# Will this change to a Trainium2 kernel pass its check?

The kernel runs 3 model parts in a row (sdxl, openelm, qwen317) on the 8 cores of one Trainium2 chip. It is written with Tile and Bass and kept as a source tree under src/, which a build step joins into one file. The check builds it, runs it in the instruction-level simulator with the race detector on, and compares the outputs with a reference. The source before the change passes.

## The change

~~~diff
--- a/src/common/exchange.py
+++ b/src/common/exchange.py
@@ -1,27 +1,23 @@
 from contextlib import contextmanager
-from src.common.order import section
 from src.common.peers import arms, route
 ALL = [list(range(8))]
-def after(k, name):
-    with section(k, "after_" + name) as s:
-        s.pool.did(s.pool.eng.keepalive_nop([s.pool.eng.lower_ap(k.t[name][:])]))
-        s.finished(s.pool, name)
+def issue(cc, recv, sends, acquire, block=False):
+    inc = 0
+    for dst, src, kind, pattern, sizes in sends:
+        inc += cc.remote_dma_broadcast_einops(dst, src, remote_sem=recv, sizes=sizes or None, **{kind: pattern})
+    cc.wait_inc(recv, inc, acquire=acquire, block_collective=block)
 def send(k, sends, acquire, block=False):
     with k.tc.collective(replica_groups=ALL, shared_outs=acquire, sems=1) as cc:
-        (recv,) = cc.sems
-        inc = 0
-        for dst, src, kind, pattern, sizes in sends:
-            inc += cc.remote_dma_broadcast_einops(dst, src, remote_sem=recv, sizes=sizes or None, **{kind: pattern})
-        cc.wait_inc(recv, inc, acquire=acquire, block_collective=block)
+        issue(cc, *cc.sems, sends, acquire, block)
+def send_groups(k, groups):
+    with k.tc.collective(replica_groups=ALL, shared_outs=[ap for _, acquire in groups for ap in acquire], sems=len(groups)) as cc:
+        for recv, (sends, acquire) in zip(cc.sems, groups):
+            issue(cc, recv, sends, acquire)
 @contextmanager
-def around(k, sends, acquire, stream=None):
-    with k.tc.collective(replica_groups=ALL, shared_outs=acquire, sems=1, stream=stream) as cc:
-        (recv,) = cc.sems
+def around(k, sends, acquire):
+    with k.tc.collective(replica_groups=ALL, shared_outs=acquire, sems=1) as cc:
         yield
-        inc = 0
-        for dst, src, kind, pattern, sizes in sends:
-            inc += cc.remote_dma_broadcast_einops(dst, src, remote_sem=recv, sizes=sizes or None, **{kind: pattern})
-        cc.wait_inc(recv, inc, acquire=acquire)
+        issue(cc, *cc.sems, sends, acquire)
 def all_gather(k, pairs, block=False, apart=False):
     if apart:
         with k.tc.collective(replica_groups=ALL, shared_outs=[dst for dst, _ in pairs], sems=len(pairs)) as cc:
--- a/src/schedule.py
+++ b/src/schedule.py
@@ -16,7 +16,7 @@
     stream = plan(k)
     with k.tc.manual_schedule():
         stream.go("x", "qkv")
-        stream.go("mem", "wo", "wcq")
+        stream.go("ckv", "wo", "wcq")
         setup.load_first(k)
         with section(k, "constants") as s:
             consts.make(s)
@@ -25,8 +25,7 @@
         setup.load(k)
         attn.run(k)
         attn.exchange(k)
-        with cross_kv.exchange(k):
-            cross_kv.run(k)
+        cross_kv.run(k)
         stream.go("wco", "gate", "up", hold=["opR", "ckR", "cvR"])
         rows.run(k)
         ffn.gather(k)
--- a/src/sdxl/attn.py
+++ b/src/sdxl/attn.py
@@ -1,9 +1,10 @@
 from src.common.arena import BF16
 from src.common.consts import make_pairs
-from src.common.exchange import scatter_sums
+from src.common.exchange import send_groups, sums_to_owners
 from src.common.order import section
 from src.common.softmax import divide, exponentials, minus_max
 from src.common.warm import warm
+from src.sdxl import cross_kv
 from src.sdxl.config import SLOTS
 class Heads:
     def __init__(self, s):
@@ -72,33 +73,35 @@
 def run(k):
     with section(k, "attn") as s:
         make_pairs(s)
-        heads = Heads(s)
+        heads, source = Heads(s), cross_kv.Products(s)
         heads.scores(0)
         heads.scores(1)
         warm(s, 8, "attn")
         heads.normalize(0)
         for u in range(2, 10):
             heads.scores(u)
-            warm(s, 1 + u % 2, "attn")
+            if u < 4:
+                warm(s, 1 + u % 2, "attn")
+            source.go(0 if u < 4 else 2 if u == 6 else 4)
             heads.normalize(u - 1)
             heads.turn(u - 2)
             if u == 6:
                 heads.mix(0)
         heads.normalize(9)
+        put = source.take()
         heads.turn(8)
         heads.mix(1)
         heads.turn(9)
-        s.pe.wait(s.act, heads.exp[9])
-        s.pe.wait(s.act, heads.mixes[1])
+        s.pe.wait(s.act, max(put, heads.exp[9], heads.mixes[1]))
         heads.project(0, (0, 1))
         heads.mix(2)
         heads.project(1, (0, 1))
         heads.project(0, (2,))
         heads.project(1, (2,))
-        s.finished(s.pe, "qT", "kTo", "kTr", "vo", "vr", "P", "PT", "ident", "mixS", "s_wo")
+        s.finished(s.pe, "qT", "kTo", "kTr", "vo", "vr", "P", "PT", "ident", "mixS", "s_wo", "memT", "s_wckv")
         s.finished(s.act, "P", "PT", "mixS", "st2", *k.pair)
         s.finished(s.dve, "P", "PT", "st2", *k.pair)
 def exchange(k):
     t = k.t
-    scatter_sums(k, t["opR"], [t["opS0"], t["opS1"]], 2)
+    send_groups(k, [(sums_to_owners(t["opR"], [t["opS0"], t["opS1"]], 2), [t["opR"][:]]), cross_kv.sends(k)])
 
--- a/src/sdxl/cross.py
+++ b/src/sdxl/cross.py
@@ -4,8 +4,9 @@
 from src.common.warm import warm
 from src.sdxl.config import KT, SCALE
 GROUPS = ((0, 4), (4, 4), (8, 2))
-def turn_keys(s):
+def turn_keys(s, free):
     t, pe, act = s.k.t, s.pe, s.act
+    pe.wait(s.dve, free)
     ck = t["ckR"][:].rearrange("p r f -> p (r f)")
     for a, n, bank in ((0, 8, 0), (8, 2, 1)):
         view = t.bank("cross", "keys_turned", bank).bitcast(BF16).rearrange("p (k n) -> p k n", k=8)
@@ -13,18 +14,16 @@
             inst = pe.eng.transpose(view[:, i, :], ck[:, 128 * (a + i):128 * (a + i) + 128], t["ident"][:, :])
         n_ = pe.did(inst)
         act.take(pe, n_, t["ckT"][:, a:a + n, :], view[:, 0:n, :])
-def queries(s, n, free):
+def queries(s, n):
     t, pe, act, dve = s.k.t, s.pe, s.act, s.dve
     p = t.pair_of("cross", "queries")
     pe.wait(dve, n)
-    pe.wait(act)
     n = project(s, p, lambda i: t["h2T"][:, i, :], lambda i: t["s_wcq"][:, i, :], range(KT))
     s.ready(pe, n, t["s_wcq"])
     cq = halves(t["cq"][:])
     a = act.take(pe, n, cq[:, 0, :], p[:, 0, 0:320], SCALE)
     d = dve.take(pe, n, cq[:, 1, :], p[:, 1, 0:320], SCALE)
     ps = t.bank("cross", "queries_turned").bitcast(BF16)[:, 0:640].rearrange("p (j n) -> p j n", j=5)
-    pe.wait(dve, free)
     pe.wait(act, a)
     for j in range(5):
         if j == 2:
--- a/src/sdxl/cross_kv.py
+++ b/src/sdxl/cross_kv.py
@@ -1,50 +1,44 @@
-from contextlib import contextmanager
 from src.common.arena import BF16
-from src.common.exchange import after, around
 from src.common.fold import add_row, halves
 from src.common.order import section
 from src.sdxl.config import CKV, KT_MEM
+RUN = 4
+def turn(s, half):
+    t, n = s.k.t, KT_MEM // 2
+    ps = t.bank("ln1", "mem", half).bitcast(BF16).rearrange("p (k n) -> p k n", k=n)
+    for i in range(n):
+        g, j = divmod(n * half + i, RUN)
+        first = 128 * RUN * g + j
+        inst = s.pe.eng.transpose(ps[:, i, :], t["mem"][:, first:128 * RUN * (g + 1):RUN], t["ident"][:, :])
+    m = s.pe.did(inst)
+    return lambda: s.act.take(s.pe, m, t["memT"][:, n * half:n * half + n, :], ps)
+class Products:
+    def __init__(self, s):
+        self.s, self.i = s, 0
+        self.ps = s.k.t.bank("attn", "product")[:, 0:2 * CKV]
+    def go(self, n):
+        s, t = self.s, self.s.k.t
+        for kk in range(self.i, min(self.i + n, KT_MEM)):
+            inst = s.pe.eng.matmul(self.ps.rearrange("p (a n) -> p a n", a=2), t["memT"][:, kk, :], t["s_wckv"][:, :, kk, :], start=kk == 0, stop=kk == KT_MEM - 1)
+            if kk == KT_MEM - 1:
+                self.made = s.pe.did(inst)
+        self.i += n
+    def take(self):
+        n = self.s.act.take(self.s.pe, self.made, self.s.k.t["ckvS"][:, :], self.ps)
+        self.s.ready(self.s.act, n, self.s.k.t["ckvS"])
+        return n
 def spread(s, i, pair):
     n, lane = add_row(s, pair, s.k.t["rows6"][:, 2 + i, :], alone=True), (s.dve, s.act)[i % 2]
-    lane.wait(s.pe, n)
-    out, src = halves(s.k.t["norm4"][:, i, :]), pair[:, :, 0:320]
-    return lane, lane.did(lane.eng.tensor_copy(out, src) if lane is s.dve else lane.eng.copy(out, src))
+    return lane, lane.take(s.pe, n, halves(s.k.t["norm4"][:, i, :]), pair[:, :, 0:320])
 def run(k):
     t = k.t
-    with section(k, "cross_kv") as s:
-        pe, act, dve = s.pe, s.act, s.dve
-        spread(s, 0, t.pair_of("cross_kv", "rows", 0))
-        spread(s, 1, t.pair_of("cross_kv", "rows", 1))
-        put = []
-        for half in range(2):
-            ps = t.bank("cross_kv", "mem", half).bitcast(BF16).rearrange("p (k n) -> p k n", k=8)
-            for i in range(8):
-                kk = 8 * half + i
-                inst = pe.eng.transpose(ps[:, i, :], t["mem"][:, 128 * kk:128 * kk + 128], t["ident"][:, :])
-            n = pe.did(inst)
-            lane, out = (act, dve)[half], t["memT"][:, 8 * half:8 * half + 8, :]
-            lane.wait(pe, n)
-            put.append((lane, lane.did(lane.eng.tensor_copy(out, ps) if half else lane.eng.copy(out, ps))))
-        free = spread(s, 2, t.pair_of("cross_kv", "rows2", 0))
-        pe.wait(*put[0])
-        pe.wait(*put[1])
-        spread(s, 3, t.pair_of("cross_kv", "rows2", 1))
-        pe.wait(*free)
-        product = t.bank("cross_kv", "product")[:, 0:2 * CKV]
-        ps = product.rearrange("p (a n) -> p a n", a=2)
-        for kk in range(KT_MEM):
-            pe.wait(*put[kk // 8])
-            inst = pe.eng.matmul(ps, t["memT"][:, kk, :], t["s_wckv"][:, :, kk, :], start=kk == 0, stop=kk == KT_MEM - 1)
-        act.wait(pe, pe.did(inst))
-        act.copy(t["ckvS"][:, :], product)
-        s.finished(pe, t["mem"], t["memT"], t["s_wckv"], t["ident"], t["rows6"], t["lanes2"])
-        s.finished(act, t["memT"], t["ckvS"], t["norm4"], k.pair[1], k.pair[2], k.pair[3])
-        s.finished(dve, t["memT"], t["norm4"], k.pair[0], k.pair[2], k.pair[3])
-@contextmanager
-def exchange(k):
+    with section(k, "spread_rows") as s:
+        for i in range(4):
+            spread(s, i, t.pair_of("cross_kv", "rows", i))
+        s.finished(s.pe, "rows6", "lanes2")
+        s.finished(s.act, "norm4", *k.pair)
+        s.finished(s.dve, "norm4", *k.pair)
+def sends(k):
     t = k.t
-    sends = [(t[dst][:], t["ckvS"][:, CKV * i:CKV * i + CKV], "repeat", "R p f -> S p R f", {}) for i, dst in enumerate(("ckR", "cvR"))]
-    with around(k, sends, [t["ckR"][:], t["cvR"][:]], stream="source"):
-        yield
-        after(k, "s_wcq")
+    return [(t[dst][:], t["ckvS"][:, CKV * i:CKV * i + CKV], "repeat", "R p f -> S p R f", {}) for i, dst in enumerate(("ckR", "cvR"))], [t["ckR"][:], t["cvR"][:]]
 
--- a/src/sdxl/ln1.py
+++ b/src/sdxl/ln1.py
@@ -2,6 +2,7 @@
 from src.common.consts import turn_vectors, vec
 from src.common.kernel import Act, Alu
 from src.common.warm import warm
+from src.sdxl import cross_kv
 from src.sdxl.config import EPS
 def stats(s, x, st, bn):
     dve = s.dve
@@ -39,9 +40,13 @@
     t, st, dve = s.k.t, s.k.t["st1"], s.dve
     s.act.eng.preload_act_table_set("natural_log_exp_and_others")
     copy = turn_vectors(s, 0, t.bank("ln1", "vectors"))
-    warm(s, 10, "ln1")
-    found = [rstd(s, st[:, 4 * j:4 * j + 4], stats(s, t[f"x{j}"], st[:, 4 * j:4 * j + 4], st[:, 8 + 24 * j:32 + 24 * j].rearrange("p (a b) -> p a b", b=6)))
-             for j in range(2)]
+    warm(s, 5, "ln1")
+    put_mem = cross_kv.turn(s, 0)
+    found = []
+    for j in range(2):
+        found.append(rstd(s, st[:, 4 * j:4 * j + 4], stats(s, t[f"x{j}"], st[:, 4 * j:4 * j + 4], st[:, 8 + 24 * j:32 + 24 * j].rearrange("p (a b) -> p a b", b=6))))
+        if j == 0:
+            put_mem()
     normed = []
     for j in range(2):
         dve.wait(s.act, found[j])
@@ -50,5 +55,7 @@
     copied = copy()
     dve.wait(dve, copied)
     s.act.wait(dve, copied)
-    return turn(s, normed)
+    ready = turn(s, normed)
+    cross_kv.turn(s, 1)()
+    return ready
 
--- a/src/sdxl/loads.py
+++ b/src/sdxl/loads.py
@@ -1,14 +1,17 @@
 import concourse.bass as bass
 from src.common.stream import runs, tiles
+from src.sdxl.config import KT_MEM
+from src.sdxl.cross_kv import RUN
 def loads(k):
     t, ins = k.t, k.ins
     half, x = k.pid % 2, ins["sdxl_x"]
     out = {"x": []}
     for j in range(2):
         out["x"].append((t[f"x{j}"], t[f"x{j}"][:, :], x[bass.ds(half * 256 + 128 * j, 128), :]))
+    out["x"] += [(t["mem"], t["mem"][:, a:a + 1024], ins["sdxl_mem"][:, a:a + 1024]) for a in (0, 1024)]
     out["qkv"] = [(t["s_w" + n], t["s_w" + n][:].rearrange("p (g j) n -> p g j n", j=2), runs(ins["sdxl_w_" + n], 5, 2)) for n in "kvq"]
-    out["mem"] = [(t["mem"], t["mem"][:], ins["sdxl_mem"][:, :])]
-    out["mem"] += [(t["s_wckv"], t["s_wckv"][:, i], tiles(ins[n])) for i, n in enumerate(("sdxl_w_ck", "sdxl_w_cv"))]
+    out["ckv"] = [(t["s_wckv"], t["s_wckv"][:, i].rearrange("p (g j) n -> p g j n", j=RUN), runs(ins[n], KT_MEM // RUN, RUN))
+                  for i, n in enumerate(("sdxl_w_ck", "sdxl_w_cv"))]
     wo, dst = ins["sdxl_w_o"], t["s_wo"]
     out["wo"] = [(dst, dst[:, 0:2, :], tiles(wo[0:256, :])), (dst, dst[0:64, 2, :], wo[256:320, :])]
     for n in ("cq", "co"):
--- a/src/sdxl/plan.py
+++ b/src/sdxl/plan.py
@@ -1,13 +1,13 @@
 from src.common.arena import F32, BF16
 BANKS = {
-    "ln1": [("turned", (0, 1, 2), ()), ("vectors", (7,), ()), ("spare", (6,), ())],
+    "ln1": [("turned", (0, 1, 2), ()), ("vectors", (7,), ()), ("spare", (6,), ()), ("mem", (5, 3), ())],
     "qkv": [("spare", (6,), ()), ("k", (4, 5, 6), ("spare",)), ("v", (7, 0), ()), ("q", (1, 2, 3), ())],
-    "attn": [("scores", (0, 1), ()), ("turned", (2, 3), ()), ("mixed", (4, 5, 6), ()), ("spare", (7,), ()),
-             ("out0", (0, 1, 7), ("scores", "spare")), ("out1", (3, 4, 5), ("turned", "mixed"))],
-    "cross_kv": [("rows", (0, 1, 2, 3), ()), ("mem", (6, 7), ()), ("rows2", (4, 5, 6, 7), ("mem",)), ("product", (4,), ("rows2",))],
+    "attn": [("scores", (0, 1), ()), ("turned", (2, 3), ()), ("mixed", (4, 5, 4), ()), ("spare", (7,), ()), ("product", (6,), ()),
+             ("out0", (0, 1, 7), ("scores", "spare")), ("out1", (3, 5, 6), ("turned", "mixed", "product"))],
+    "cross_kv": [("rows", tuple(range(8)), ())],
     "rows": [("sums", (0, 1), ()), ("small", (2,), ()), ("turned", (3,), ()), ("vectors", (7,), ()), ("spare", (6,), ())],
-    "cross": [("keys_turned", (4, 5), ()), ("queries", (4, 5), ("keys_turned",)), ("queries_turned", (6,), ()), ("scores", (0, 1, 2), ()),
-              ("turned", (0, 1, 2), ("scores",)), ("spare", (3,), ()), ("mixed", (6, 7), ("queries_turned",)), ("next", (4, 5), ("queries",))],
+    "cross": [("keys_turned", (7, 6), ()), ("queries", (4, 5), ()), ("queries_turned", (6,), ("keys_turned",)), ("scores", (0, 1, 2), ()),
+              ("turned", (0, 1, 2), ("scores",)), ("spare", (3,), ()), ("mixed", (6, 7), ("queries_turned", "keys_turned")), ("next", (4, 5), ("queries",))],
     "ffn": [("spare", (7,), ()), ("ring", tuple(range(8)), ("spare",))],
     "sum": [("sums", (6, 7), ()), ("spare", (4,), ())],
 }
@@ -15,7 +15,7 @@
     ("s_wq", 0, [128, 10, 320], BF16, "setup", "s_self"),
     ("s_wk", 6400, [128, 10, 320], BF16, "setup", "s_self"),
     ("s_wv", 12800, [128, 10, 320], BF16, "setup", "s_self"),
-    ("s_wckv", 19200, [128, 2, 16, 160], BF16, "setup", "s_ckv"),
+    ("s_wckv", 19200, [128, 2, 16, 160], BF16, "setup", "s_self"),
     ("s_wo", 29440, [128, 3, 1280], BF16, "setup", "s_self"),
     *((f"opS{m}", 47360 + 2560 * m, [128, 1280], BF16, "s_self", "s_mix") for m in range(2)),
     ("s_wcq", 60160, [128, 10, 1280], BF16, "setup", "s_cq"),
@@ -31,8 +31,8 @@
     ("norm4", 161792, [128, 4, 640], BF16, "s_ckv", "s_rows"),
     ("xg", 199680, [128, 640], F32, "s_rows", "s_rows"),
     ("opR", 37120, [64, 8, 640], BF16, "s_self", "s_oproj"),
-    ("ckR", 141312, [128, 8, 160], BF16, "s_ckv", "s_rows"),
-    ("cvR", 143872, [128, 8, 160], BF16, "s_ckv", "s_rows"),
+    ("ckR", 141312, [128, 8, 160], BF16, "s_self", "s_rows"),
+    ("cvR", 143872, [128, 8, 160], BF16, "s_self", "s_rows"),
     ("h3Ra", 146432, [128, 8, 320], BF16, "s_ag", "s_ffn"),
     ("h3Rb", 151552, [128, 8, 320], BF16, "s_ag", "s_ffn"),
     ("rsR", 156672, [128, 8, 640], BF16, "s_rs", "e_in"),
@@ -51,9 +51,9 @@
     ("PT", 198656, [128, 2, 4, 256], BF16, "s_self", "s_self"),
     ("mixS", 202752, [128, 3, 256], BF16, "s_self", "s_self"),
     ("xr", 204800, [128, 640], BF16, "setup", "s_oproj"),
-    ("mem", 111360, [128, 2048], BF16, "setup", "s_ckv"),
-    ("memT", 115456, [128, 16, 128], BF16, "s_ckv", "s_ckv"),
-    ("ckvS", 146432, [128, 320], BF16, "s_ckv", "s_ckv"),
+    ("mem", 111360, [128, 2048], BF16, "setup", "s_self"),
+    ("memT", 115456, [128, 16, 128], BF16, "s_self", "s_self"),
+    ("ckvS", 146432, [128, 320], BF16, "s_self", "s_mix"),
     ("ckT", 179712, [128, 10, 128], BF16, "s_rows", "s_rows"),
     ("c_xn", 182272, [128, 640], BF16, "s_rows", "s_rows"),
     ("h2T", 183552, [128, 10, 64], BF16, "s_rows", "s_rows"),
--- a/src/sdxl/qkv.py
+++ b/src/sdxl/qkv.py
@@ -29,8 +29,8 @@
         for i, m in enumerate(SLOTS):
             cols = slice(128 * i, 128 * i + m)
             project("q", i, m, HALF, lambda kk: t["s_wq"][:, kk, cols], hT, (dve, act)[i % 2], t["qT"][0:m, i, :], SCALE)
-        s.finished(s.pe, "s_wq", "s_wk", "s_wv", "hT", "xn0", "xn1", "ident", "vstage0")
-        s.finished(act, "qT", "hT", "st1", "vecs0", "epsc", *k.pair)
+        s.finished(s.pe, "s_wq", "s_wk", "s_wv", "hT", "xn0", "xn1", "ident", "vstage0", "mem")
+        s.finished(act, "qT", "hT", "st1", "vecs0", "epsc", "memT", *k.pair)
         s.finished(dve, "qT", "hT", "st1", "vecs0", "x0", "x1", "xn0", "xn1", *k.pair)
 def exchange(k):
     t = k.t
--- a/src/sdxl/rows.py
+++ b/src/sdxl/rows.py
@@ -23,15 +23,14 @@
 def run(k):
     t = k.t
     with section(k, "rows") as s:
-        copy = turn_vectors(s, 1, t.bank("rows", "vectors"))
+        copied = turn_vectors(s, 1, t.bank("rows", "vectors"))()
         sums = t.pair_of("rows", "sums")
         warm(s, 6, "rows")
         start_from(s, sums, t["xr"], t["ident"], t["rows6"][:, 0, :])
         n = add_partial(s, sums)
-        cross.turn_keys(s)
         n, kept = norm(s, sums, n, 0, t["c_xn"], t["h2T"])
-        copied = copy()
-        q = cross.queries(s, n, copied)
+        cross.turn_keys(s, copied)
+        q = cross.queries(s, n)
         sums = t.pair_of("cross", "next")
         cross.attend(s, q, kept)
         n = project(s, sums, lambda i: t["cmT"][:, i, :], lambda i: t["s_wco"][:, i, :], range(KT), first=False)
~~~

## Review

What do section, wait, did, take, ready and finished do in src/common/order.py?

~~~text
$ cat -n src/common/order.py | sed -n '1,46p'
1	from contextlib import contextmanager
2	from concourse import mybir
3	class Lane:
4	    def __init__(self, name, eng, sem):
5	        self.name, self.eng, self.sem = name, eng, sem
6	        self.start()
7	    def start(self):
8	        self.n, self.seen = 0, {}
9	    def did(self, inst):
10	        inst.then_inc(self.sem, 1)
11	        self.n += 1
12	        return self.n
13	    def wait(self, lane, n=None):
14	        n = lane.n if n is None else n
15	        if self.seen.get(lane.name, 0) < n:
16	            self.eng.wait_ge(lane.sem, n)
17	            self.seen[lane.name] = n
18	    def copy(self, out, src, scale=None):
19	        if self.name == "act":
20	            return self.did(self.eng.copy(out, src) if scale is None else self.eng.activation(out, src, mybir.ActivationFunctionType.Copy, scale=scale))
21	        if scale is None:
22	            return self.did(self.eng.tensor_copy(out, src))
23	        return self.did(self.eng.tensor_scalar(out=out, in0=src, scalar1=scale, scalar2=None, op0=mybir.AluOpType.mult))
24	    def take(self, pe, n, out, src, scale=None):
25	        self.wait(pe, n)
26	        return self.copy(out, src, scale)
27	class Section:
28	    def __init__(self, k, done):
29	        self.k, self.done, self.last = k, done, []
30	        self.pe, self.act, self.dve, self.pool = (k.lanes[n] for n in ("pe", "act", "dve", "pool"))
31	        for lane in k.lanes.values():
32	            lane.start()
33	    def ready(self, lane, n, *tensors):
34	        self.done.setdefault((lane.sem, n), []).extend(t[:] for t in tensors)
35	    def finished(self, lane, *tensors):
36	        self.last.append((lane, [self.k.t[t] if isinstance(t, str) else t for t in tensors]))
37	    def close(self):
38	        for lane, tensors in self.last:
39	            self.ready(lane, lane.n, *tensors)
40	@contextmanager
41	def section(k, name):
42	    done = {}
43	    with k.tc.tile_critical(name=name, done=done):
44	        s = Section(k, done)
45	        yield s
46	        s.close()
~~~

order.py lines 13 to 46 showed that a section restarts the lane counts and hands tensors over at a lane's count through done. Which banks, offsets and sections does src/sdxl/plan.py give to the uses and tensors that the change moves?

~~~text
$ cat -n src/sdxl/plan.py | sed -n '1,72p'
1	from src.common.arena import F32, BF16
2	BANKS = {
3	    "ln1": [("turned", (0, 1, 2), ()), ("vectors", (7,), ()), ("spare", (6,), ())],
4	    "qkv": [("spare", (6,), ()), ("k", (4, 5, 6), ("spare",)), ("v", (7, 0), ()), ("q", (1, 2, 3), ())],
5	    "attn": [("scores", (0, 1), ()), ("turned", (2, 3), ()), ("mixed", (4, 5, 6), ()), ("spare", (7,), ()),
6	             ("out0", (0, 1, 7), ("scores", "spare")), ("out1", (3, 4, 5), ("turned", "mixed"))],
7	    "cross_kv": [("rows", (0, 1, 2, 3), ()), ("mem", (6, 7), ()), ("rows2", (4, 5, 6, 7), ("mem",)), ("product", (4,), ("rows2",))],
8	    "rows": [("sums", (0, 1), ()), ("small", (2,), ()), ("turned", (3,), ()), ("vectors", (7,), ()), ("spare", (6,), ())],
9	    "cross": [("keys_turned", (4, 5), ()), ("queries", (4, 5), ("keys_turned",)), ("queries_turned", (6,), ()), ("scores", (0, 1, 2), ()),
10	              ("turned", (0, 1, 2), ("scores",)), ("spare", (3,), ()), ("mixed", (6, 7), ("queries_turned",)), ("next", (4, 5), ("queries",))],
11	    "ffn": [("spare", (7,), ()), ("ring", tuple(range(8)), ("spare",))],
12	    "sum": [("sums", (6, 7), ()), ("spare", (4,), ())],
13	}
14	REGIONS = [
15	    ("s_wq", 0, [128, 10, 320], BF16, "setup", "s_self"),
16	    ("s_wk", 6400, [128, 10, 320], BF16, "setup", "s_self"),
17	    ("s_wv", 12800, [128, 10, 320], BF16, "setup", "s_self"),
18	    ("s_wckv", 19200, [128, 2, 16, 160], BF16, "setup", "s_ckv"),
19	    ("s_wo", 29440, [128, 3, 1280], BF16, "setup", "s_self"),
20	    *((f"opS{m}", 47360 + 2560 * m, [128, 1280], BF16, "s_self", "s_mix") for m in range(2)),
21	    ("s_wcq", 60160, [128, 10, 1280], BF16, "setup", "s_cq"),
22	    ("s_wco", 85760, [128, 10, 1280], BF16, "setup", "s_rows"),
23	    ("s_wg", 0, [128, 10, 640], BF16, "s_mix", "s_ffn"),
24	    ("s_wu", 12800, [128, 10, 640], BF16, "s_mix", "s_ffn"),
25	    ("s_wdn", 111360, [128, 5, 1280], BF16, "s_mix", "s_ffn"),
26	    ("permS", 130304, [128, 128], BF16, "setup", "e_in"),
27	    ("stl", 132352, [128, 20], F32, "s_rows", "s_rows"),
28	    ("resid", 133376, [128, 640], F32, "s_oproj", "end"),
29	    ("rows6", 166912, [2, 6, 640], BF16, "setup", "s_rows"),
30	    ("row_down", 135936, [2, 640], BF16, "setup", "e_in"),
31	    ("norm4", 161792, [128, 4, 640], BF16, "s_ckv", "s_rows"),
32	    ("xg", 199680, [128, 640], F32, "s_rows", "s_rows"),
33	    ("opR", 37120, [64, 8, 640], BF16, "s_self", "s_oproj"),
34	    ("ckR", 141312, [128, 8, 160], BF16, "s_ckv", "s_rows"),
35	    ("cvR", 143872, [128, 8, 160], BF16, "s_ckv", "s_rows"),
36	    ("h3Ra", 146432, [128, 8, 320], BF16, "s_ag", "s_ffn"),
37	    ("h3Rb", 151552, [128, 8, 320], BF16, "s_ag", "s_ffn"),
38	    ("rsR", 156672, [128, 8, 640], BF16, "s_rs", "e_in"),
39	    ("y0R", 166912, [128, 8, 640], BF16, "s_ffn", "end"),
40	    *((f"x{j}", 156672 + 2560 * j, [128, 1280], BF16, "setup", "s_self") for j in range(2)),
41	    *((f"xn{j}", 161792 + 2560 * j, [128, 1280], BF16, "s_self", "s_self") for j in range(2)),
42	    ("st1", 132608, [128, 64], F32, "s_self", "s_self"),
43	    ("st2", 132864, [128, 30], F32, "s_self", "s_self"),
44	    ("hT", 177152, [128, 10, 256], BF16, "s_self", "s_self"),
45	    ("qT", 187392, [128, 3, 256], BF16, "s_self", "s_self"),
46	    ("kTo", 188928, [128, 3, 256], BF16, "s_self", "s_self"),
47	    ("kTr", 190464, [128, 3, 256], BF16, "s_self", "s_self"),
48	    ("vo", 192000, [128, 2, 320], BF16, "s_self", "s_self"),
49	    ("vr", 193280, [128, 2, 320], BF16, "s_self", "s_self"),
50	    ("P", 194560, [128, 4, 512], BF16, "s_self", "s_self"),
51	    ("PT", 198656, [128, 2, 4, 256], BF16, "s_self", "s_self"),
52	    ("mixS", 202752, [128, 3, 256], BF16, "s_self", "s_self"),
53	    ("xr", 204800, [128, 640], BF16, "setup", "s_oproj"),
54	    ("mem", 111360, [128, 2048], BF16, "setup", "s_ckv"),
55	    ("memT", 115456, [128, 16, 128], BF16, "s_ckv", "s_ckv"),
56	    ("ckvS", 146432, [128, 320], BF16, "s_ckv", "s_ckv"),
57	    ("ckT", 179712, [128, 10, 128], BF16, "s_rows", "s_rows"),
58	    ("c_xn", 182272, [128, 640], BF16, "s_rows", "s_rows"),
59	    ("h2T", 183552, [128, 10, 64], BF16, "s_rows", "s_rows"),
60	    ("cq", 184832, [128, 640], BF16, "s_rows", "s_rows"),
61	    ("cqT", 186112, [128, 10, 64], BF16, "s_rows", "s_rows"),
62	    ("cmT", 187392, [128, 10, 64], BF16, "s_rows", "s_rows"),
63	    ("cP", 194560, [128, 10, 128], BF16, "s_rows", "s_rows"),
64	    ("cPT", 197120, [128, 10, 128], BF16, "s_rows", "s_rows"),
65	    ("stc", 132864, [128, 32], F32, "s_rows", "s_rows"),
66	    ("f_xn", 177152, [128, 640], BF16, "s_rows", "s_rows"),
67	    ("h3S", 178432, [128, 10, 64], BF16, "s_rows", "s_ag"),
68	    ("hid", 187392, [128, 5, 512], BF16, "s_ffn", "s_ffn"),
69	    ("gel", 192512, [128, 2, 512], BF16, "s_ffn", "s_ffn"),
70	    *((f"rsS{m}", 194560 + 2560 * m, [128, 1280], BF16, "s_ffn", "s_rs") for m in range(4)),
71	    ("y0", 204800, [128, 640], BF16, "e_in", "end"),
72	]
~~~

The change rewrites run in src/sdxl/attn.py. Which banks, lanes and waits do scores, normalize, turn, mix and project use there before the change?

~~~text
$ cat -n src/sdxl/attn.py | sed -n '1,73p'
1	from src.common.arena import BF16
2	from src.common.consts import make_pairs
3	from src.common.exchange import scatter_sums
4	from src.common.order import section
5	from src.common.softmax import divide, exponentials, minus_max
6	from src.common.warm import warm
7	from src.sdxl.config import SLOTS
8	class Heads:
9	    def __init__(self, s):
10	        self.s = s
11	        self.exp, self.norm, self.turned, self.put, self.mixes = {}, {}, {}, {}, {}
12	    def cols(self, u):
13	        st = self.s.k.t["st2"]
14	        return st[:, 3 * u:3 * u + 1], st[:, 3 * u + 1:3 * u + 2], st[:, 3 * u + 2:3 * u + 3]
15	    def scores(self, u):
16	        s, t = self.s, self.s.k.t
17	        hd, j = u // 2, u % 2
18	        i, rows = hd // 2, slice(64 * (hd % 2), 64 * (hd % 2) + 64)
19	        ps, (nmax, tot, _) = t.bank("attn", "scores", u % 2), self.cols(u)
20	        if u > 1:
21	            s.pe.wait(s.act, self.exp[u - 2])
22	        for half, keys in enumerate((t["kTo"], t["kTr"])):
23	            inst = s.pe.eng.matmul(ps[:, 256 * half:256 * half + 256], t["qT"][rows, i, 128 * j:128 * j + 128], keys[rows, i, :], start=True, stop=True)
24	        n = minus_max(s, s.pe.did(inst), ps, nmax)
25	        if u >= 4:
26	            s.act.wait(s.pe, self.turned[u - 4])
27	        self.exp[u] = exponentials(s, n, [ps], [t["P"][:, u % 4, :]], nmax, tot)
28	    def normalize(self, u):
29	        _, tot, inv = self.cols(u)
30	        self.norm[u] = divide(self.s, self.exp[u], [self.s.k.t["P"][:, u % 4, :]], tot, inv)
31	    def turn(self, u):
32	        s, t, hd, j = self.s, self.s.k.t, u // 2, u % 2
33	        pt = t.bank("attn", "turned", hd % 2).bitcast(BF16).rearrange("p (k n) -> p k n", k=4)
34	        s.pe.wait(s.dve, self.norm[u])
35	        if hd >= 2:
36	            s.pe.wait(*self.put[hd - 2])
37	        for kt in range(4):
38	            inst = s.pe.eng.transpose(pt[:, kt, 128 * j:128 * j + 128], t["P"][:, u % 4, 128 * kt:128 * kt + 128], t["ident"][:, :])
39	        self.turned[u] = s.pe.did(inst)
40	        if j:
41	            lane = s.dve if hd % 2 else s.act
42	            if hd >= 2:
43	                lane.wait(s.pe, self.mixed)
44	            self.put[hd] = lane, lane.take(s.pe, self.turned[u], t["PT"][:, hd % 2], pt)
45	    def mix(self, i):
46	        s, t, m = self.s, self.s.k.t, SLOTS[i]
47	        heads = range(2 * i, 2 * i + m // 64)
48	        for hd in heads:
49	            s.pe.wait(*self.put[hd])
50	        mp = t.bank("attn", "mixed", i)[:, 0:256]
51	        for kt in range(4):
52	            v = (t["vo"], t["vr"])[kt // 2][:, kt % 2, :]
53	            for hd in heads:
54	                p = 64 * (hd % 2)
55	                inst = s.pe.eng.matmul(mp[p:p + 64, :], v[:, 64 * hd:64 * hd + 64], t["PT"][:, hd % 2, kt, :], start=kt == 0, stop=kt == 3)
56	        self.mixed = s.pe.did(inst)
57	        order = lambda ap, axes: ap.rearrange(f"p ({axes}) -> p r m t", r=8, m=2)
58	        self.mixes[i] = s.act.take(s.pe, self.mixed, order(t["mixS"][0:m, i, :], "m r t"), order(mp[0:m, :], "r m t"))
59	    def project(self, m, slots):
60	        s, t, used = self.s, self.s.k.t, {}
61	        for n, ps in enumerate(t.banks("attn", f"out{m}")):
62	            a, width = 512 * n, min(512, 1280 - 512 * n)
63	            for i in slots:
64	                s.pe.wait(s.act, self.mixes[i])
65	                rows = SLOTS[i]
66	                inst = s.pe.eng.matmul(ps[:, 0:width], t["mixS"][0:rows, i, 128 * m:128 * m + 128], t["s_wo"][0:rows, i, a:a + width], start=i == 0, stop=i == 2)
67	            if slots[-1] == 2:
68	                lane = (s.dve, s.act)[(n + m) % 2]
69	                used[lane.name] = lane, lane.take(s.pe, s.pe.did(inst), t[f"opS{m}"][:, a:a + width], ps[:, 0:width])
70	        for lane, n in used.values():
71	            s.ready(lane, n, t[f"opS{m}"])
72	def run(k):
73	    with section(k, "attn") as s:
~~~

The change moves the transposes of mem into the qkv section, through ln1. What does src/sdxl/qkv.py run around ln1, and which waits precede writes to banks 3 and 5 that mem now takes in ln1?

~~~text
$ cat -n src/sdxl/qkv.py | sed -n '1,37p'
1	from src.common.exchange import to_sibling
2	from src.common.matmul import accumulate
3	from src.common.order import section
4	from src.common.warm import warm
5	from src.sdxl import ln1
6	from src.sdxl.config import HALF, HEADS, SCALE, SLOTS
7	def run(k):
8	    t = k.t
9	    with section(k, "qkv") as s:
10	        act, dve, pool = s.act, s.dve, s.pool
11	        s.finished(pool, "kTo")
12	        pool.did(pool.eng.memset(t["kTo"][64:128, 2, :], 0.0))
13	        ready = ln1.run(s)
14	        warm(s, 2, "qkv")
15	        hT = lambda kk: t["hT"][:, kk, :]
16	        def project(what, i, m, n, lhs, rhs, lane, out, scale=None):
17	            ps = t.bank("qkv", what, i)[0:m, 0:n]
18	            lane.take(s.pe, accumulate(s, ps, lhs, rhs, ready, ready=ready), out, ps, scale)
19	        for i, m in enumerate(SLOTS):
20	            cols = slice(128 * i, 128 * i + m)
21	            project("k", i, m, HALF, lambda kk: t["s_wk"][:, kk, cols], hT, (act, dve)[i % 2], t["kTo"][0:m, i, :])
22	        s.ready(act, act.n, t["kTo"])
23	        s.ready(dve, dve.n, t["kTo"])
24	        for j in range(2):
25	            project("v", j, 128, 64 * HEADS, lambda kk: t["hT"][:, kk, 128 * j:128 * j + 128], lambda kk: t["s_wv"][:, kk, :],
26	                    (dve, act)[j], t["vo"][:, j, :])
27	        s.ready(act, act.n, t["vo"])
28	        s.ready(dve, dve.n, t["vo"])
29	        for i, m in enumerate(SLOTS):
30	            cols = slice(128 * i, 128 * i + m)
31	            project("q", i, m, HALF, lambda kk: t["s_wq"][:, kk, cols], hT, (dve, act)[i % 2], t["qT"][0:m, i, :], SCALE)
32	        s.finished(s.pe, "s_wq", "s_wk", "s_wv", "hT", "xn0", "xn1", "ident", "vstage0")
33	        s.finished(act, "qT", "hT", "st1", "vecs0", "epsc", *k.pair)
34	        s.finished(dve, "qT", "hT", "st1", "vecs0", "x0", "x1", "xn0", "xn1", *k.pair)
35	def exchange(k):
36	    t = k.t
37	    to_sibling(k, "siblings", [(t["kTr"], t["kTo"]), (t["vr"], t["vo"])])
~~~

In the change ln1 takes the transposes of mem, one half after its first warm and the other at its end. What order on the tensor, scalar and vector lanes does src/sdxl/ln1.py set up, and what does turn return?

~~~text
$ cat -n src/sdxl/ln1.py | sed -n '1,53p'
1	from src.common.arena import BF16
2	from src.common.consts import turn_vectors, vec
3	from src.common.kernel import Act, Alu
4	from src.common.warm import warm
5	from src.sdxl.config import EPS
6	def stats(s, x, st, bn):
7	    dve = s.dve
8	    for i in range(4):
9	        n = dve.did(dve.eng.bn_stats(out=bn[:, i, :], in_=x[:, 320 * i:320 * i + 320]))
10	    dve.wait(dve, n)
11	    return dve.did(dve.eng.bn_aggr(out=st[:, 0:2], in_=bn))
12	def rstd(s, st, n):
13	    act, r = s.act, st[:, 2:3]
14	    act.wait(s.dve, n)
15	    act.wait(act, act.did(act.eng.activation(r, st[:, 1:2], Act.Ln, bias=s.k.eps[EPS])))
16	    return act.did(act.eng.activation(r, r, Act.Exp, scale=-0.5))
17	def turn(s, normed):
18	    k, t, pe, act, dve = s.k, s.k.t, s.pe, s.act, s.dve
19	    banks = t.banks("ln1", "turned")
20	    views = [b.bitcast(BF16).rearrange("p (k n) -> p k n", k=4) for b in banks]
21	    turned, ready = {}, {}
22	    for j in range(2):
23	        pe.wait(dve, normed[j])
24	        for kk in range(10):
25	            inst = pe.eng.transpose(views[kk // 4][:, kk % 4, 128 * j:128 * j + 128], t[f"xn{j}"][:, 256 * (kk // 2) + kk % 2:256 * (kk // 2) + 256:2], t["ident"][:, :])
26	            if kk % 4 == 3 or kk == 9:
27	                turned[kk // 4] = pe.did(inst)
28	    for kk in range(10):
29	        out, src = t["hT"][:, kk, :], views[kk // 4][:, kk % 4, :]
30	        g, b = (vec(k, name, 5 * (kk % 2) + kk // 2) for name in ("sdxl_g_a", "sdxl_b_a"))
31	        if kk < 4:
32	            act.wait(pe, turned[kk // 4])
33	            ready[kk] = act, act.did(act.eng.activation(out, src, Act.Identity, bias=b, scale=g))
34	        else:
35	            dve.wait(pe, turned[kk // 4])
36	            ready[kk] = dve, dve.did(dve.eng.tensor_scalar(out=out, in0=src, scalar1=g, scalar2=b, op0=Alu.mult, op1=Alu.add))
37	    return {kk: ready[kk] for kk in (4, 0, 5, 6, 1, 7, 2, 8, 3, 9)}
38	def run(s):
39	    t, st, dve = s.k.t, s.k.t["st1"], s.dve
40	    s.act.eng.preload_act_table_set("natural_log_exp_and_others")
41	    copy = turn_vectors(s, 0, t.bank("ln1", "vectors"))
42	    warm(s, 10, "ln1")
43	    found = [rstd(s, st[:, 4 * j:4 * j + 4], stats(s, t[f"x{j}"], st[:, 4 * j:4 * j + 4], st[:, 8 + 24 * j:32 + 24 * j].rearrange("p (a b) -> p a b", b=6)))
44	             for j in range(2)]
45	    normed = []
46	    for j in range(2):
47	        dve.wait(s.act, found[j])
48	        normed.append(dve.did(dve.eng.tensor_scalar(out=t[f"xn{j}"][:, :], in0=t[f"x{j}"][:, :], scalar1=st[:, 4 * j:4 * j + 1],
49	                                                    scalar2=st[:, 4 * j + 2:4 * j + 3], op0=Alu.subtract, op1=Alu.mult)))
50	    copied = copy()
51	    dve.wait(dve, copied)
52	    s.act.wait(dve, copied)
53	    return turn(s, normed)
~~~

Hazards now: A, bank 3 (mem half 1, act) against q slot 2 in qkv; B, bank 6 product against out1; C, bank reuse in cross; D, the dropped after. For A: which waits does accumulate in src/common/matmul.py emit?

~~~text
$ cat -n src/common/matmul.py | sed -n '1,34p'
1	from src.common.kernel import Alu
2	def accumulate(s, ps, lhs, rhs, steps, first=True, last=True, ready=None):
3	    steps = list(steps)
4	    for i in steps:
5	        if ready:
6	            s.pe.wait(*ready[i])
7	        inst = s.pe.eng.matmul(ps, lhs(i), rhs(i), start=first and i == steps[0], stop=last and i == steps[-1])
8	    return s.pe.did(inst) if last else None
9	def gated(s, banks, gate, up, tmp, free, out, func, gate_bias=None, up_bias=None):
10	    act, dve, (gq, gp, g), (uq, up_, u) = s.act, s.dve, gate, up
11	    act.wait(s.pe, g)
12	    act.wait(dve, free)
13	    a = act.did(act.eng.activation(tmp, gp, func, **({} if gate_bias is None else dict(bias=gate_bias))))
14	    dve.wait(s.pe, u)
15	    dve.wait(act, a)
16	    if up_bias is None:
17	        n = dve.did(dve.eng.tensor_tensor(out=out, in0=up_, in1=tmp, op=Alu.mult))
18	    else:
19	        n = dve.did(dve.eng.scalar_tensor_tensor(out=out, in0=up_, scalar=up_bias, in1=tmp, op0=Alu.add, op1=Alu.mult))
20	    if banks:
21	        banks.read(gq, act, a)
22	        banks.read(uq, dve, n)
23	    return n
24	def partial_sums(s, banks, lhs, w, steps, ready, tiles, lanes):
25	    for m, out in enumerate(tiles):
26	        used = {}
27	        for n, a in enumerate(range(0, out.shape[-1], 512)):
28	            width = min(512, out.shape[-1] - a)
29	            q, ps = banks.take()
30	            c = accumulate(s, ps[:, 0:width], lambda i: lhs(i, m), lambda i: w(i)[:, a:a + width], steps, ready=ready)
31	            lane = lanes[n % len(lanes)]
32	            used[lane.name] = banks.read(q, lane, lane.take(s.pe, c, out[:, a:a + width], ps[:, 0:width]))
33	        for lane, c in used.values():
34	            s.ready(lane, c, out)
~~~

Where do queries, attend and the later uses in src/sdxl/cross.py wait on act or dve before writing banks 6 and 7, and before reading ckT?

~~~text
$ cat -n src/sdxl/cross.py | sed -n '1,80p'
1	from src.common.arena import BF16
2	from src.common.fold import halves, project, start_from
3	from src.common.softmax import divide, exponentials, minus_max
4	from src.common.warm import warm
5	from src.sdxl.config import KT, SCALE
6	GROUPS = ((0, 4), (4, 4), (8, 2))
7	def turn_keys(s):
8	    t, pe, act = s.k.t, s.pe, s.act
9	    ck = t["ckR"][:].rearrange("p r f -> p (r f)")
10	    for a, n, bank in ((0, 8, 0), (8, 2, 1)):
11	        view = t.bank("cross", "keys_turned", bank).bitcast(BF16).rearrange("p (k n) -> p k n", k=8)
12	        for i in range(n):
13	            inst = pe.eng.transpose(view[:, i, :], ck[:, 128 * (a + i):128 * (a + i) + 128], t["ident"][:, :])
14	        n_ = pe.did(inst)
15	        act.take(pe, n_, t["ckT"][:, a:a + n, :], view[:, 0:n, :])
16	def queries(s, n, free):
17	    t, pe, act, dve = s.k.t, s.pe, s.act, s.dve
18	    p = t.pair_of("cross", "queries")
19	    pe.wait(dve, n)
20	    pe.wait(act)
21	    n = project(s, p, lambda i: t["h2T"][:, i, :], lambda i: t["s_wcq"][:, i, :], range(KT))
22	    s.ready(pe, n, t["s_wcq"])
23	    cq = halves(t["cq"][:])
24	    a = act.take(pe, n, cq[:, 0, :], p[:, 0, 0:320], SCALE)
25	    d = dve.take(pe, n, cq[:, 1, :], p[:, 1, 0:320], SCALE)
26	    ps = t.bank("cross", "queries_turned").bitcast(BF16)[:, 0:640].rearrange("p (j n) -> p j n", j=5)
27	    pe.wait(dve, free)
28	    pe.wait(act, a)
29	    for j in range(5):
30	        if j == 2:
31	            pe.wait(dve, d)
32	        inst = pe.eng.transpose(ps[:, j, :], t["cq"][:, 128 * j:128 * j + 128], t["ident"][:, :])
33	    n = dve.take(pe, pe.did(inst), t["cqT"][:].rearrange("p (c j) n -> p j c n", c=2), ps.rearrange("p j (c n) -> p j c n", c=2))
34	    pe.wait(dve, n)
35	    return n
36	def attend(s, q, kept):
37	    k, t, pe, act, dve = s.k, s.k.t, s.pe, s.act, s.dve
38	    st = t["stc"]
39	    nmax, tot, inv = st[:, 0:10], st[:, 10:20], st[:, 20:30]
40	    banks, turned_in = t.banks("cross", "scores"), t.banks("cross", "turned")
41	    cv = t["cvR"][:].rearrange("p r f -> p (r f)")
42	    scored, exps = [], []
43	    def softmax(g):
44	        b0, n = GROUPS[g]
45	        ps, m = scored[g]
46	        cols = slice(b0, b0 + n)
47	        m = minus_max(s, m, ps[:, 0:n, :], nmax[:, cols])
48	        exps.append(exponentials(s, m, [ps[:, b, :] for b in range(n)], [t["cP"][:, b, :] for b in range(b0, b0 + n)], nmax[:, cols], tot[:, cols]))
49	    def turn(g):
50	        b0, n = GROUPS[g]
51	        cols = slice(b0, b0 + n)
52	        pe.wait(dve, divide(s, exps[g], [t["cP"][:, b, :] for b in range(b0, b0 + n)], tot[:, cols], inv[:, cols]))
53	        pt = turned_in[g].bitcast(BF16).rearrange("p (b n) -> p b n", b=8)
54	        for b in range(n):
55	            inst = pe.eng.transpose(pt[:, b, :], t["cP"][:, b0 + b, :], t["ident"][:, :])
56	        return dve.take(pe, pe.did(inst), t["cPT"][:, b0:b0 + n, :], pt[:, 0:n, :])
57	    def mix(g, put):
58	        b0, n = GROUPS[g]
59	        pe.wait(dve, put)
60	        mp = t.bank("cross", "mixed", g // 2).rearrange("p (b n) -> p b n", b=8)
61	        lo = b0 - 8 * (g // 2)
62	        for b in range(n):
63	            for p in range(2):
64	                i = b0 + b
65	                inst = pe.eng.matmul(mp[64 * p:64 * p + 64, lo + b, :], cv[:, 128 * i + 64 * p:128 * i + 64 * p + 64], t["cPT"][:, i, 64 * p:64 * p + 64], start=True, stop=True)
66	        m = pe.did(inst)
67	        if g:
68	            a, b, src = ((0, 8, mp[:, 0:8, :]), (8, 10, mp[:, 0:2, :]))[g - 1]
69	            pe.wait(act, act.take(pe, m, t["cmT"][:, a:b, :], src))
70	    for (b0, n), bank in zip(GROUPS, banks):
71	        ps = bank.rearrange("p (b n) -> p b n", b=4)
72	        pe.wait(dve, q)
73	        for b in range(n):
74	            for p in range(2):
75	                rows = slice(64 * p, 64 * p + 64)
76	                inst = pe.eng.matmul(ps[rows, b, :], t["cqT"][rows, b0 + b, :], t["ckT"][rows, b0 + b, :], start=True, stop=True)
77	        scored.append((ps, pe.did(inst)))
78	    pe.wait(dve, kept)
79	    start_from(s, t.pair_of("cross", "next"), t["resid"], t["identf"], t["rows6"][:, 1, :])
80	    warm(s, 2, "cross")
~~~

matmul.py lines 5 to 8 showed accumulate waits only on ready, and ln1 ready ends at the act activations before the second mem copy, so no read line orders bank 3's act read before q slot 2; hazard A weighs most. Attn banks (B) and cross banks (C) carry waits in printed lines. Does the race detector cover PSUM?

~~~text
$ grep -rnE '[Rr]ace.?[Dd]etect|happens.before|vector.?clock' docs
(library or docs, not printed)
~~~

In qkv's path the printed PE waits are ln1.py line 23 and matmul.py line 6, neither on the second mem copy. In docs, 02-psum.md line 206 pointed to a bank rule of the detector. How far does that rule, around lines 180 to 225, cover an act read against a later PE write?

~~~text
$ cat -n docs/trainium-docs/memories/02-psum.md | sed -n '180,225p'
(library or docs, not printed)
~~~

Where do the docs say whether Tile adds waits between instructions inside one tile_critical section, which would order bank 3 without a lane wait?

~~~text
$ grep -rnE tile_critical docs/trainium-docs/programming-models/02-tile.md
(library or docs, not printed)
~~~

In the PE order of the qkv section, which bank does warm use and which instructions does it emit (src/common/warm.py)?

~~~text
$ grep -rnE . src/common/warm.py
1:def warm(s, n, stage):
2:    ident = s.k.t["ident"]
3:    moving = ident[:, :].unsqueeze(1).broadcast_to([128, 4, 128])
4:    bank = s.k.t.bank(stage, "spare")
5:    for _ in range(n):
6:        s.pe.eng.matmul(bank, ident[:, :], moving, start=True, stop=True)
~~~

Which lane counts do exponentials and divide in src/common/softmax.py return, so that the max of put, exp[9] and mixes[1] compares counts of one lane?

~~~text
$ cat -n src/common/softmax.py | sed -n '1,16p'
1	from src.common.kernel import Act, Alu, AX
2	def minus_max(s, n, ps, out):
3	    s.dve.wait(s.pe, n)
4	    return s.dve.did(s.dve.eng.tensor_reduce(out=out, in_=ps, axis=AX.X, op=Alu.max, negate=True))
5	def exponentials(s, n, ps, P, nmax, tot):
6	    s.act.wait(s.dve, n)
7	    for b, (src, out) in enumerate(zip(ps, P)):
8	        n = s.act.did(s.act.eng.activation(out, src, Act.Exp, bias=nmax[:, b:b + 1], accum_out=tot[:, b:b + 1]))
9	    return n
10	def divide(s, n, P, tot, inv):
11	    dve = s.dve
12	    dve.wait(s.act, n)
13	    dve.wait(dve, dve.did(dve.eng.reciprocal(inv, tot)))
14	    for b, out in enumerate(P):
15	        n = dve.did(dve.eng.tensor_scalar(out=out, in0=out, scalar1=inv[:, b:b + 1], scalar2=None, op0=Alu.mult))
16	    return n
~~~

02-tile.md line 118 says Tile puts no waits between the instructions of a critical body, and 02-psum.md line 206 says the detector reports accesses of two engines to the same quadrant of one bank that nothing orders, so A stands. warm showed PE work with no act wait, and softmax showed act counts for exp. Does the check report an unordered access on bank 3 in qkv?

## Verdict

1. The change moves the mem transposes into ln1 (banks 5 and 3), the product into attn (bank 6), and both sends into one collective.
2. Bank 3 before: ln1 did not use it, so q slot 2 (plan.py line 4) needed no wait.
3. Now ln1.run calls turn(s, 1)() after ready exists. PE fills bank 3 and act copies it to memT after the hT activations. PE then runs k, v and q; accumulate (matmul.py lines 5-7) waits on ready alone, whose act counts stop at hT slices 0 to 3 (ln1.py lines 31-33), before that copy. q slot 2 writes bank 3 with no wait on the copy; qkv.py lines 17-31 add none. 02-tile.md line 118: Tile puts no waits between the instructions of a critical body. 02-psum.md line 206: such a pair is reported. This likely fires.
4. Bank 5: put_mem precedes hT slice 0 on act, so the ready waits cover k slot 1.
5. Attn banks: the max of put, exp[9] and mixes[1] covers banks 4, 5, 6; put[3] covers bank 3.
6. Cross banks: free covers bank 7; pe.wait(act, a) follows the key copies, covering bank 6 and ckT.
7. The dropped after stays open, weighed as likely harmless.

Forecast: data race.

## The check

~~~text
tile_stack_sdxl_openelm_qwen317.py: 41 modules, 1598 lines
E   concourse.bass_interp.WorkerRaceCondition: Worker process crashed during simulation: 1 (exit code 1), 2 (exit code 1), 3 (exit code 1), 4 (exit code 1), 5 (exit code 1), 6 (exit code 1), 7 (exit code 1), 8 (exit code 1)
E   Worker 1 raised bass_rust.PsumBankConflict: PSUM bank conflict (core 0): PE WRITE(pair1) and the earlier Activation READ(pair1) both use PSUM bank 3, partitions 0-31, and nothing orders them: the earlier instruction is Activation instruction #12 and engine PE is only synchronized with Activation instructions through #11. Two engines may not access one 2048-byte PSUM bank within the same 32-partition quadrant at the same time, reads included and whether or not their bytes overlap (here partitions 0-127 on Activation and 0-63 on PE): the bank is one single-ported RAM per partition and the hardware does not arbitrate. On trn2 the NEFF runs to completion and NRT reports TRAINIUM_NC_ERROR_TYPE_PSUM_COLLISION (NRT_EXEC_COMPLETED_WITH_ERR, code 1004), a colliding read can return corrupted data and a colliding Activation or DVE write is mostly dropped; measured for every pairing of a PE write, an Activation read or write and a DVE read or write in one block, clean across quadrants and across banks. Order the two with a semaphore wait, or put them on different banks. (neuron-cc's schedule
E   Prior Instruction I-378 : ACT TensorCopy wait:S[lane_pe]>=9 out=[dt.bfloat16@timed_kernel/memT_154_set+1024:[[2048, 128], [1, 1024]]] in=[dt.bfloat16@pair1_set+1024:[[2048, 128], [1, 1024]]]  update:S[lane_act]++1 layer=timed_kernel
E   Current Instruction I-475 :  PE Matmult out=[dt.float32@pair1_set+512:[[1024, 64], [1, 256]]] in=[dt.bfloat16@timed_kernel/hT_143_set+1024:[[2560, 128], [1, 256]], dt.bfloat16@timed_kernel/s_wq_111_set+1536:[[3200, 128], [1, 64]]] start_tensor_calc=True stop_tensor_calc=False tile_size=(128, 64) tile_position=(0, 0)  layer=timed_kernel
E   Prior READ AP: PhysicalAccessPattern(ap=[[2048, 128], [1, 1024]], offset=1024, dtype=dt.bfloat16, dynamic_ap_info=None, memref='pair1', memsetref='pair1_set', shape_register=None, bass_ap=None)
E   Current WRITE AP: PhysicalAccessPattern(ap=[[1024, 64], [1, 256]], offset=512, dtype=dt.float32, dynamic_ap_info=None, memref='pair1', memsetref='pair1_set', shape_register=None, bass_ap=None)
E   Prior Instruction Traceback:
E     File "test_sim_stack_sdxl_openelm_qwen317.py", line 1161, in test_tile_stack_sdxl_openelm_qwen317
E       _rtest()
E     File "test_sim_stack_sdxl_openelm_qwen317.py", line 867, in test_tile_stack_sdxl_openelm_qwen317
E       _ret = tile_stack_sdxl_openelm_qwen317_kernel(tc, ins, outs)
E     File "src/main.py:13, in tile_stack_sdxl_openelm_qwen317_kernel
E       schedule__run(common_kernel__Kernel(tc, ins, outs, schedule__STEPS))
E     File "src/schedule.py:23, in schedule__run
E       sdxl_qkv__run(k)
E     File "src/sdxl/qkv.py:13, in sdxl_qkv__run
E       ready = sdxl_ln1__run(s)
E     File "src/sdxl/ln1.py:59, in sdxl_ln1__run
E       sdxl_cross_kv__turn(s, 1)()
E     File "src/sdxl/cross_kv.py:14, in <lambda>
E       return lambda: s.act.take(s.pe, m, t["memT"][:, n * half:n * half + n, :], ps)
E     File "src/common/order.py:26, in take
E       return self.copy(out, src, scale)
E     File "src/common/order.py:20, in copy
E       return self.did(self.eng.copy(out, src) if scale is None else self.eng.activation(out, src, common_order__mybir.ActivationFunctionType.Copy, scale=scale))
E   Current Instruction Traceback:
E     File "test_sim_stack_sdxl_openelm_qwen317.py", line 1161, in test_tile_stack_sdxl_openelm_qwen317
E       _rtest()
E     File "test_sim_stack_sdxl_openelm_qwen317.py", line 867, in test_tile_stack_sdxl_openelm_qwen317
E       _ret = tile_stack_sdxl_openelm_qwen317_kernel(tc, ins, outs)
E     File "src/main.py:13, in tile_stack_sdxl_openelm_qwen317_kernel
E       schedule__run(common_kernel__Kernel(tc, ins, outs, schedule__STEPS))
E     File "src/schedule.py:23, in schedule__run
E       sdxl_qkv__run(k)
E     File "src/sdxl/qkv.py:31, in sdxl_qkv__run
E       project("q", i, m, sdxl_config__HALF, lambda kk: t["s_wq"][:, kk, cols], hT, (dve, act)[i % 2], t["qT"][0:m, i, :], sdxl_config__SCALE)
E     File "src/sdxl/qkv.py:18, in project
E       lane.take(s.pe, common_matmul__accumulate(s, ps, lhs, rhs, ready, ready=ready), out, ps, scale)
E     File "src/common/matmul.py:7, in common_matmul__accumulate
E       inst = s.pe.eng.matmul(ps, lhs(i), rhs(i), start=first and i == steps[0], stop=last and i == steps[-1])
E   (The other workers' errors are in this exception's `raised`, and on stderr.)
1 failed
~~~

## Finding the cause

The output answers yes: PE is synchronized with Activation through #11 while the bank 3 read is Activation #12, at qkv.py line 31 against ln1.py line 59. This patch asks whether one PE wait on the count of that copy, before the q projections, orders bank 3 and lets the rest of the changed kernel run to its comparison.

PsumBankConflict names bank 3 (pair1): the earlier access is the Activation copy of the second mem half into memT (I-378, Activation #12, from ln1.py line 59 through cross_kv.py line 14), the later one the PE matmul of q slot 2 (I-475, qkv.py line 31). PE is synchronized with Activation only through #11. accumulate (matmul.py lines 5 to 7) waits only on the counts in ready; the act counts there belong to hT slices 0 to 3, which ln1 queues before cross_kv.turn(s, 1)(), so the copy has a later count that no PE wait reaches. The new line ("mem", (5, 3), ()) in plan.py together with turn(s, 1)() in ln1.py set it off, because q slot 2 holds bank 3 of the qkv stage.

~~~diff
--- a/src/sdxl/ln1.py
+++ b/src/sdxl/ln1.py
@@ -56,6 +56,5 @@
     dve.wait(dve, copied)
     s.act.wait(dve, copied)
     ready = turn(s, normed)
-    cross_kv.turn(s, 1)()
-    return ready
+    return ready, cross_kv.turn(s, 1)()
 
--- a/src/sdxl/qkv.py
+++ b/src/sdxl/qkv.py
@@ -10,7 +10,7 @@
         act, dve, pool = s.act, s.dve, s.pool
         s.finished(pool, "kTo")
         pool.did(pool.eng.memset(t["kTo"][64:128, 2, :], 0.0))
-        ready = ln1.run(s)
+        ready, put = ln1.run(s)
         warm(s, 2, "qkv")
         hT = lambda kk: t["hT"][:, kk, :]
         def project(what, i, m, n, lhs, rhs, lane, out, scale=None):
@@ -26,6 +26,7 @@
                     (dve, act)[j], t["vo"][:, j, :])
         s.ready(act, act.n, t["vo"])
         s.ready(dve, dve.n, t["vo"])
+        s.pe.wait(act, put)
         for i, m in enumerate(SLOTS):
             cols = slice(128 * i, 128 * i + m)
             project("q", i, m, HALF, lambda kk: t["s_wq"][:, kk, cols], hT, (dve, act)[i % 2], t["qT"][0:m, i, :], SCALE)
~~~

The check likely passes: the added PE wait on the act count of the second mem copy orders the bank 3 read before q slot 2. No cycle is expected, since that copy waits only for PE transposes queued earlier. Later sections of the changed kernel were not run before, so a second fault stays possible.

~~~text
tile_stack_sdxl_openelm_qwen317.py: 41 modules, 1598 lines
Relative error of output 0 in the simulator: 4.892e-03
Relative error of output 1 in the simulator: 6.229e-03
Relative error of output 2 in the simulator: 7.330e-03
1 passed
~~~

The fix was run again with one part left out at a time (lines of the changed kernel):
- src/sdxl/ln1.py:59: needed; without it: E   ValueError: too many values to unpack (expected 2)
- src/sdxl/qkv.py:13: needed; without it: E   TypeError: tuple indices must be integers or slices, not dict
- src/sdxl/qkv.py:29: needed; without it: E   concourse.bass_interp.WorkerRaceCondition: Worker process crashed during simulation: 1 (exit code 1), 2 (exit code 1), 3 (exit code 1), 4 (exit code 1), 5 (exit code 1), 6 (exit code 1), 7 (exit c

## Why

In the changed kernel, ln1.py line 59 has Activation copy the second mem half from PSUM bank 3 (pair1) into memT, after the hT activations whose counts went into ready. The q projection of slot 2 (qkv.py line 31) then writes bank 3, and accumulate in matmul.py waits on ready alone. The check raised PsumBankConflict: the read was Activation instruction #12, and PE was synchronized with Activation through #11. With s.pe.wait(act, put) added before the q projections the check passed; with that line alone left out, a WorkerRaceCondition came back.

In the qkv section of these versions, projections into PSUM banks that Activation or DVE had read during ln1 held where an earlier PE wait reached that read's count or a later one on its lane, and q slot 2 failed where none did.

Read before the verdict: src/common/order.py:1-46, src/sdxl/plan.py:1-72, src/sdxl/attn.py:1-73, src/sdxl/qkv.py:1-37, src/sdxl/ln1.py:1-53, src/common/matmul.py:1-34, src/sdxl/cross.py:1-80, docs/trainium-docs/memories/02-psum.md:180-225, src/common/softmax.py:1-16.
